# Will this change to a Trainium2 kernel pass its check?

The kernel runs 3 model parts in a row (electra, cnx2, lstm) on the 8 cores of one Trainium2 chip. It is written with Tile and Bass and kept as a source tree under src/, which a build step joins into one file. The check builds it, runs it in the instruction-level simulator with the race detector on, and compares the outputs with a reference. The source before the change passes.

## The change

~~~diff
--- a/src/cnx2/ffn.py
+++ b/src/cnx2/ffn.py
@@ -1,15 +1,12 @@
 from concourse import mybir
 from concourse.alu_op_type import AluOpType as Op
 from src.cnx2.config import COL, HK, KT, MT, OWN, PAD, POS, WIN
-from src.common.pe import zero
 from src.common.views import windows
 Act = mybir.ActivationFunctionType
 UP = ((3, 0), (3, 1), (0, 0))
 def up(env, s, b):
     nc, a, pe, act, dve = env.nc, env.arena, s.pe, s.act, s.dve
-    s.need(nc.tensor, f"c_wup{b}", "ones", "zeros")
-    for k in range(KT if b == 0 else 0):
-        zero(env, s.take((k // 2, k % 2)))
+    s.need(nc.tensor, f"c_wup{b}")
     ps = [s.take(bank)[:, PAD:PAD + POS] for bank in UP]
     hall = [a[f"c_hall{h}"][:].rearrange("p r (k t) -> p r k t", k=HK) for h in range(2)]
     def part(m, h):
--- a/src/cnx2/layer.py
+++ b/src/cnx2/layer.py
@@ -1,6 +1,7 @@
 from src.cnx2 import conv, ffn, finish, prepare, response
 from src.common.exchange import Mail
-from src.common.pe import spin
+from src.common.pe import linger, spin
+BANKS = tuple((k // 2, k % 2) for k in range(6))
 def run(env, s, loads, work):
     h_mail, y_mail = ([Mail(env, f"c_{n}{h}", renew=h == 1) for h in range(2)] for n in "hy")
     z_mail = Mail(env, "c_z", renew=True)
@@ -19,9 +20,13 @@
         if b == 0:
             prepare.diagonals(env, s, 1, 0, 3)
         pause(3 * b, h_mail[1])
-        spin(env, s, (1, 0), 3)
+        first, then = (BANKS[0:3], BANKS[3:6]) if b == 0 else (BANKS[2:3], ())
+        for bank in first:
+            spin(env, s, bank, 1)
         s.need(env.nc.tensor, f"c_wup{b}")
-        spin(env, s, (1, 0), 2)
+        for bank in then:
+            spin(env, s, bank, 1)
+        linger(env, s, (1, 0), (h_mail[0].sent, h_mail[0].sent.n), 1)
         ffn.up(env, s, b)
         response.share(env, s, b, z_mail)
         pause(3 * b + 1, z_mail)
@@ -35,7 +40,8 @@
         pause(3 * b + 2, y_mail[1])
         if b == 0:
             prepare.diagonals(env, s, 1, 5, 7)
-        spin(env, s, (3, 1), 3)
+        spin(env, s, (3, 1), 3 if b == 0 else 1)
+        linger(env, s, (3, 1), (y_mail[0].sent, y_mail[0].sent.n), 1)
         finish.add(env, s, b == 1)
     for h in range(2):
         s.need(env.nc.gpsimd, f"c_y1{h}")
--- a/src/common/pe.py
+++ b/src/common/pe.py
@@ -1,11 +1,11 @@
-def zero(env, bank):
-    a = env.arena
-    return env.nc.tensor.matmul(bank, lhsT=a["ones"][:], rhs=a["zeros"][:], start=True, stop=True)
 def spin(env, s, bank, n):
     a, ps = env.arena, s.take(bank)
     for _ in range(n):
         for j in range(4):
             env.nc.tensor.matmul(ps[32 * j:32 * j + 32, :], lhsT=a["ones"][:, 0:32], rhs=a["zeros"][:], start=True, stop=True)
+def linger(env, s, bank, sent, n):
+    sent[0].hold(env.nc.tensor, sent[1])
+    spin(env, s, bank, n)
 def transpose(env, out, src, ident):
     return env.nc.tensor.matmul(out, lhsT=src, rhs=ident, start=True, stop=True)
 
--- a/src/electra/rows.py
+++ b/src/electra/rows.py
@@ -3,7 +3,7 @@
 from src.cnx2 import prepare
 from src.common import columns, norm
 from src.common.constants import edge_masks
-from src.common.pe import spin
+from src.common.pe import linger, spin
 from src.electra.config import D, EPS, HEADS, KEEP
 Act = mybir.ActivationFunctionType
 HALF = D // 2
@@ -53,6 +53,7 @@
         cols = slice(HALF * half, HALF * half + HALF)
         nc.tensor.matmul(bank[half], lhsT=a["ident"][0:KEEP, 0:KEEP], rhs=a["e_res"][:, cols], start=True, stop=False)
         nc.tensor.matmul(bank[half], lhsT=a["ones"][0:1, 0:KEEP], rhs=a["e_rows"][0:1, 0, cols], start=False, stop=False)
+    linger(env, s, (3, 1), s.board["e_mix_sent"][0], 3)
     s.need(nc.tensor, "e_mixR")
     for half in range(2):
         for h in range(HEADS):
--- /dev/null
+++ b/src/lstm/last.py
@@ -0,0 +1,105 @@
+from concourse import mybir
+from concourse.alu_op_type import AluOpType as Op
+from src.common.exchange import Mail
+from src.common.pe import linger, transpose
+from src.lstm.config import SLOTS, UNITS
+from src.lstm.post import HALF, Post
+Act = mybir.ActivationFunctionType
+BLOCK = 64
+class Last(Post):
+    banks = {"project": (0, 0), "flip": (0, 1), "up": (0, 0), "turn": ((1, 1), (0, 1), (1, 1)), "down": ((3, 0), (2, 0), (2, 1)), "total": ((3, 1), (0, 0))}
+    root = "act"
+    def __init__(self, *args):
+        super().__init__(*args)
+        self.second = Mail(self.env, "l_x2")
+    def share_x(self):
+        a, env, r, i = self.a, self.env, self.r, self.ring
+        x, xT = self.X(), a["l_xT"][:, i, :, :].rearrange("p h r -> p (h r)")
+        half = lambda mail, h: mail.send(env, x[:, 6 * h:6 * h + 6, :], xT[:, r * h:r * h + r], "repeat", "R (k q) f -> S (q R) k f", k=6, q=16)
+        self.need(self.nc.gpsimd, "xT", "st")
+        half(self.x_mail, 0)
+        m = self.x_mail.send(env, a["l_stall"][0:r, i, :, :], a["l_st"][0:r, i, :], "repeat", "R p f -> S p R f")
+        self.note("x", (self.x_mail.arrived, m))
+        self.note("x_sent", (self.x_mail.sent, self.x_mail.sent.n))
+        self.note("xb", (self.second.arrived, half(self.second, 1)))
+    def up(self, first, end):
+        a, nc, s, bank, x = self.a, self.nc, self.s, self.banks["up"], self.X()
+        if first == 0:
+            self.scale()
+            linger(self.env, s, (1, 0), s.board[f"x_sent{self.g}"][0], 2)
+        else:
+            self.need(nc.tensor, "xb")
+        self.need(nc.tensor, "x")
+        ps = (s.take(bank) if first == 0 else a.banks[bank[0]][:, bank[1], :])[0:self.r, 0:384]
+        for k in range(first, end):
+            mm = nc.tensor.matmul(ps, lhsT=x[:, k, :], rhs=a["l_wmup"][:, k, :], start=k == 0, stop=k == SLOTS - 1)
+        if end == SLOTS:
+            self.note("up", (s.pe, s.pe(mm)))
+            s.done(s.pe, s.pe.n, "l_X", "l_wmup")
+    def finish(self):
+        a, nc, s, r, i = self.a, self.nc, self.s, self.r, self.ring
+        ps, mv = a.banks[self.banks["up"][0]][0:r, self.banks["up"][1], :], a["l_mv"][0:r, i, :]
+        cols = [slice(128 * m, 128 * m + 128) for m in range(3)]
+        self.need(nc.vector, "up", "scale")
+        s.need(nc.vector, "l_sums")
+        z = []
+        for c in cols:
+            zf = s.dve(nc.vector.scalar_tensor_tensor(out=a["l_zf"][0:r, c], in0=a["l_sums"][0:r, c], scalar=mv[:, 0:1], in1=ps[:, c], op0=Op.mult, op1=Op.add))
+            s.dve.hold(nc.vector, zf)
+            z.append(s.dve(nc.vector.tensor_scalar_mul(a["l_z"][0:r, i, c], a["l_zf"][0:r, c], mv[:, 2:3])))
+        s.give(self.banks["up"], s.dve, zf)
+        hid = [self.hidden(m, cols[m], z[m]) for m in range(2)]
+        self.env.stream.hold(nc.tensor, "l_wmdown")
+        banks = [s.take(bank)[0:r, :] for bank in self.banks["down"]]
+        for m in range(3):
+            if m == 1:
+                hid.append(self.hidden(2, cols[2], z[2]))
+            s.act.hold(nc.tensor, hid[m])
+            w = a["l_wmdown"][:, m, :].rearrange("p (s n f) -> p n s f", s=8, n=3)
+            for n in range(3):
+                mm = nc.tensor.matmul(banks[n].rearrange("p (s f) -> p s f", s=8), lhsT=a["l_hid"][:, i, m, 0:r], rhs=w[:, n], start=m == 0, stop=m == 2)
+                if m == 2:
+                    self.leave(n, banks[n], s.pe(mm))
+        s.done(s.pe, s.pe.n, "l_hid", "l_wmdown", "l_z", "ident")
+        s.done(s.act, s.act.n, "l_hid", "l_bmup", "l_psend")
+        s.done(s.dve, s.dve.n, "l_z", "l_zf", "l_mv", "l_sums", "l_psend")
+    def hidden(self, m, cols, z):
+        a, nc, s, r, bank = self.a, self.nc, self.s, self.r, self.banks["turn"][m]
+        ps = s.take(bank)[:, 0:r]
+        s.dve.hold(nc.tensor, z)
+        s.pe.hold(nc.scalar, s.pe(transpose(self.env, ps, a["l_z"][0:r, self.ring, cols], a["ident"][0:r, 0:r])))
+        s.need(nc.scalar, "l_bmup")
+        h = s.act(nc.scalar.activation(a["l_hid"][:, self.ring, m, 0:r], ps, Act.Relu, bias=a["l_bmup"][:, m:m + 1]))
+        s.give(bank, s.act, h)
+        return h
+    def leave(self, n, ps, mark):
+        a, nc, s, r = self.a, self.nc, self.s, self.r
+        out = a["l_psend"][0:r, self.ring, 512 * n:512 * n + 512]
+        if n == 1:
+            s.pe.hold(nc.scalar, mark)
+            line, m = s.act, s.act(nc.scalar.activation(out, ps, Act.Copy))
+        else:
+            s.pe.hold(nc.vector, mark)
+            line, m = s.dve, s.dve(nc.vector.tensor_copy(out=out, in_=ps))
+        s.give(self.banks["down"][n], line, m)
+        line.hold(nc.gpsimd, m)
+        dst = a["l_precv"][0:r, self.g, :, BLOCK * n:BLOCK * n + BLOCK]
+        self.note("precv", (self.p_mail.arrived, self.p_mail.send(self.env, dst, out, "rearrange", "R p (S f) -> S p R f")))
+    def total(self):
+        a, nc, s, g, r = self.a, self.nc, self.s, self.g, self.r
+        linger(self.env, s, (1, 0), (self.p_mail.sent, self.p_mail.sent.n), 1)
+        self.need(nc.tensor, "precv")
+        for h, bank in enumerate(self.banks["total"]):
+            c = slice(HALF * h, HALF * h + HALF)
+            ps = s.take(bank)[0:r, 0:HALF]
+            self.bias(ps, "l_bmd", c)
+            for k in range(8):
+                mm = nc.tensor.matmul(ps, lhsT=a["ident"][0:r, 0:r], rhs=a["l_precv"][0:r, g, k, c], start=False, stop=k == 7)
+            s.pe.hold(nc.vector, s.pe(mm))
+            m = s.dve(nc.vector.tensor_tensor(out=a["l_own"][0:r, self.ring, c], in0=ps, in1=a["l_xo"][0:r, g, c], op=Op.add))
+            s.dve.hold(nc.gpsimd, m)
+            arrived = self.o_mail.send(self.env, a[f"l_out{g}"][0:r, :, c], a["l_own"][0:r, self.ring, c], "repeat", "R p f -> S p R f")
+        s.done(self.o_mail.arrived, arrived, f"l_out{g}")
+        s.done(s.pe, s.pe.n, "l_precv", "ident", "l_bmd", "ones")
+        s.done(s.dve, s.dve.n, "l_own", "l_xo")
+
--- a/src/lstm/layer.py
+++ b/src/lstm/layer.py
@@ -1,21 +1,22 @@
 from concourse import mybir
 from src.common import tables
 from src.common.exchange import Mail
-from src.common.pe import spin
+from src.common.pe import linger, spin
 from src.electra import leave
 from src.lstm import prepare, rows
 from src.lstm.config import STEPS, TILES
+from src.lstm.last import Last
 from src.lstm.post import Post
 from src.lstm.recur import Recurrence
 Act = mybir.ActivationFunctionType
 FILL = {
-    0: "rows 0, spin 4", 1: "rows 1, columns, spin 3", 2: "rows 2, bias, gain 0 6", 3: "sums 0 6, gain 6 12", 4: "0.project, spin 2, 0.flip",
-    5: "0.up 0 6, sums 6 9", 6: "sums 9 12, 0.up 6 12", 7: "0.turn, spin 1, 0.down 0 1", 8: "1.project, spin 2, 1.flip",
-    9: "0.down 2, 1.up 0 5", 10: "1.up 5 12", 11: "1.turn, 2.project 0, 1.down 0",
+    0: "rows 0, spin 6", 1: "rows 1, columns, spin 6", 2: "rows 2, bias, gain 0 6, spin 2", 3: "sums 0 6, gain 6 12, spin 2", 4: "0.project, spin 2, 0.flip",
+    5: "sums 6 12, spin 2", 6: "0.up 0 12", 7: "0.turn, spin 1, 0.down 0 1", 8: "0.down 2, 1.project", 9: "1.flip, spin 5", 10: "0.total, spin 3",
+    11: "1.up 0 6, 2.project 0",
 }
-LEE = {1: "y0", 2: "y0", 3: "y0", 4: "y0", 5: "0.share_x", 9: "1.share_x", 10: "0.share_parts"}
-TAIL = """2.project 1, 0.total, 0.share_out, 2.flip, 2.share_x, sqrt, 1.down 1 2, 1.share_parts, 2.up 0 12, 2.turn, 2.down 0 1 2,
-    2.share_parts, 1.total, 1.share_out, 2.total, 2.share_out"""
+LEE = {1: "y0", 2: "y0", 3: "y0", 4: "y0", 5: "0.share_x", 9: "0.share_parts", 10: "1.share_x", 11: "0.share_out"}
+TAIL = """2.project 1, 1.up 6 9, 2.flip, 2.share_x, sqrt, 1.up 9 12, spin 3, 1.turn, 1.down 0, 2.up 0 6, 1.down 1, 2.up 6 12, 1.down 2, 1.share_parts,
+    2.finish, 1.total, 1.share_out, 2.total"""
 RESIDUAL = {1: 0, 2: 1, 7: 2}
 STORES = {6: "e_y0all", 7: "l_y1r"}
 class Stages:
@@ -44,7 +45,7 @@
 def run(env, s, behind_y1, loads):
     env.stream.issue(s, behind_y1, gate=s.board["y1_sent"][0])
     mails = {n: Mail(env, f"l_{n}") for n in ("x0", "x1", "p0", "p1", "p2", "o0", "o1", "o2")}
-    posts = [Post(env, s, g, steps, mails[f"x{g % 2}"], mails[f"p{g}"], mails[f"o{g}"], g == len(TILES) - 1) for g, steps in enumerate(TILES)]
+    posts = [(Last if g == 2 else Post)(env, s, g, steps, mails[f"x{g % 2}"], mails[f"p{g}"], mails[f"o{g}"]) for g, steps in enumerate(TILES)]
     rec, y0 = Recurrence(env, s), leave.Share(env)
     stages = Stages(env, s, posts, y0)
     tables.warm(env, s, Act.Sigmoid)
@@ -83,6 +84,8 @@
         rec.gates_x(i + 1)
     rec.share(i)
     stages(FILL[i])
+    if i + 1 < STEPS:
+        linger(env, s, (1, 0), (rec.mails[i % 2].sent, rec.mails[i % 2].sent.n), 1)
     if i in RESIDUAL:
         posts[RESIDUAL[i]].residual()
 
--- a/src/lstm/post.py
+++ b/src/lstm/post.py
@@ -6,11 +6,11 @@
 Act = mybir.ActivationFunctionType
 HALF = UNITS // 2
 RINGS = {"project": (3, 1), "flip": (2, 0), "up": (3, 0), "turn": (2, 1), "down": ((3, 0), (2, 0), (2, 1)), "total": (3, 1)}
-LAST = {"project": (0, 0), "flip": (0, 1), "up": (1, 0), "turn": (1, 1), "down": ((0, 0), (0, 1), (1, 0)), "total": (1, 1)}
 class Post:
-    def __init__(self, env, s, g, steps, x_mail, p_mail, o_mail, last):
-        self.env, self.s, self.g, self.a, self.nc, self.steps, self.last = env, s, g, env.arena, env.nc, steps, last
-        self.r, self.ring, self.banks = BATCH * len(steps), g % 2, LAST if last else RINGS
+    banks, root = RINGS, "pool"
+    def __init__(self, env, s, g, steps, x_mail, p_mail, o_mail):
+        self.env, self.s, self.g, self.a, self.nc, self.steps = env, s, g, env.arena, env.nc, steps
+        self.r, self.ring = BATCH * len(steps), g % 2
         self.x_mail, self.p_mail, self.o_mail = x_mail, p_mail, o_mail
     def note(self, key, *marks):
         self.s.note(f"{key}{self.g}", *marks)
@@ -31,10 +31,10 @@
         if rows.start:
             self.s.pool.hold(self.nc.gpsimd, self.s.pool.n)
         self.s.done(self.s.pool, self.s.pool.n, "l_xres")
-    def bias(self, ps, name):
+    def bias(self, ps, name, cols=slice(0, UNITS)):
         a = self.a
         self.env.stream.hold(self.nc.tensor, name)
-        self.nc.tensor.matmul(ps, lhsT=a["ones"][0:1, 0:ps.shape[0]], rhs=a[name][:], start=True, stop=False)
+        self.nc.tensor.matmul(ps, lhsT=a["ones"][0:1, 0:ps.shape[0]], rhs=a[name][:, cols], start=True, stop=False)
     def keep(self, step):
         a, s, k = self.a, self.s, BATCH * self.steps.index(step)
         if k == 0:
@@ -106,9 +106,8 @@
     def scale(self):
         a, nc, s, r, i = self.a, self.nc, self.s, self.r, self.ring
         self.need(nc.vector, "x")
-        root = "act" if self.last else "pool"
-        m = norm.row_scale(self.env, s, a["l_stall"][0:r, i, :, :].rearrange("p r f -> p (r f)"), 8, a["l_mv"][0:r, i, :], EPS, root=root)
-        self.note("scale", (s.dve if root == "act" else s.pool, m))
+        m = norm.row_scale(self.env, s, a["l_stall"][0:r, i, :, :].rearrange("p r f -> p (r f)"), 8, a["l_mv"][0:r, i, :], EPS, root=self.root)
+        self.note("scale", (s.dve if self.root == "act" else s.pool, m))
         s.done(s.dve, s.dve.n, "l_stall", "l_mv")
         s.done(s.pool, s.pool.n, "l_mv", "half")
         s.done(s.act, s.act.n, "l_mv")
~~~

## Review

The diff replaces the last post group by a class Last in src/lstm/last.py that inherits from Post and overrides stages. Which methods of Post does Last keep, and which marks and banks do they use? This look reads the first part of src/lstm/post.py, named in the diff.

~~~text
$ cat -n src/lstm/post.py | sed -n '1,80p'
1	from concourse import bass, mybir
2	from concourse.alu_op_type import AluOpType as Op
3	from src.common import norm
4	from src.common.pe import transpose
5	from src.lstm.config import BATCH, EPS, MID, SLOTS, UNITS, weight_slot
6	Act = mybir.ActivationFunctionType
7	HALF = UNITS // 2
8	RINGS = {"project": (3, 1), "flip": (2, 0), "up": (3, 0), "turn": (2, 1), "down": ((3, 0), (2, 0), (2, 1)), "total": (3, 1)}
9	LAST = {"project": (0, 0), "flip": (0, 1), "up": (1, 0), "turn": (1, 1), "down": ((0, 0), (0, 1), (1, 0)), "total": (1, 1)}
10	class Post:
11	    def __init__(self, env, s, g, steps, x_mail, p_mail, o_mail, last):
12	        self.env, self.s, self.g, self.a, self.nc, self.steps, self.last = env, s, g, env.arena, env.nc, steps, last
13	        self.r, self.ring, self.banks = BATCH * len(steps), g % 2, LAST if last else RINGS
14	        self.x_mail, self.p_mail, self.o_mail = x_mail, p_mail, o_mail
15	    def note(self, key, *marks):
16	        self.s.note(f"{key}{self.g}", *marks)
17	    def need(self, engine, *keys):
18	        self.s.need(engine, *(f"{key}{self.g}" for key in keys))
19	    def before(self, key, engine, n=1):
20	        if self.g >= n:
21	            self.s.need(engine, f"{key}{self.g - n}")
22	    def residual(self):
23	        a, g, r, row = self.a, self.g, self.r, BATCH * self.steps[0]
24	        rows = slice(row % 128, row % 128 + r)
25	        src = a["l_y1r"][rows, row // 128, bass.ds(self.env.pid["pool"] % 4 * UNITS, UNITS)]
26	        self.s.need(self.nc.gpsimd, f"l_y1r{row // 128}")
27	        self.before("xo_made", self.nc.gpsimd, 2)
28	        if rows.start:
29	            self.s.pool.hold(self.nc.gpsimd, self.s.pool.n)
30	        self.note("xres", (self.s.pool, self.s.pool(self.nc.gpsimd.tensor_copy(out=a["l_xres"][0:r, self.ring, :], in_=src))))
31	        if rows.start:
32	            self.s.pool.hold(self.nc.gpsimd, self.s.pool.n)
33	        self.s.done(self.s.pool, self.s.pool.n, "l_xres")
34	    def bias(self, ps, name):
35	        a = self.a
36	        self.env.stream.hold(self.nc.tensor, name)
37	        self.nc.tensor.matmul(ps, lhsT=a["ones"][0:1, 0:ps.shape[0]], rhs=a[name][:], start=True, stop=False)
38	    def keep(self, step):
39	        a, s, k = self.a, self.s, BATCH * self.steps.index(step)
40	        if k == 0:
41	            self.before("kept_read", self.nc.vector)
42	        m = s.dve(self.nc.vector.tensor_copy(out=a["l_tr"][:, :, k:k + BATCH], in_=a["l_hT"][:, step + 1, :].rearrange("p (c b) -> p c b", b=BATCH)))
43	        self.note("kept", (s.dve, m))
44	        s.done(s.dve, m, "l_tr", "l_hT")
45	    def project(self, part=None):
46	        a, nc, s, g, r = self.a, self.nc, self.s, self.g, self.r
47	        bank, xo = self.banks["project"], a["l_xo"][0:r, g, :]
48	        ps = (a.banks[bank[0]][:, bank[1], :] if part else s.take(bank))[:, 0:UNITS]
49	        if part:
50	            out, h = ps[r - BATCH:r, :], lambda c: a["l_hT"][:, self.steps[-1] + 1, BATCH * c:BATCH * c + BATCH]
51	        else:
52	            n = r if part is None else r - BATCH
53	            out, h = ps[0:n, :], lambda c: a["l_tr"][:, c, 0:n]
54	            self.need(nc.tensor, "kept")
55	        self.env.stream.hold(nc.tensor, "l_wo")
56	        self.bias(out, "l_bo")
57	        for c in range(SLOTS):
58	            mm = nc.tensor.matmul(out, lhsT=h(c), rhs=a["l_wo"][:, weight_slot(c), :], start=False, stop=c == SLOTS - 1)
59	        m = s.pe(mm)
60	        self.note("kept_read", (s.pe, m))
61	        if part == 0:
62	            return
63	        s.pe.hold(nc.vector, m)
64	        self.need(nc.vector, "xres")
65	        self.before("flipped", nc.vector, 2)
66	        self.before("x_sent", nc.vector, 2)
67	        x = [s.dve(nc.vector.tensor_tensor(out=out, in0=ps[0:r, :], in1=a["l_xres"][0:r, self.ring, :], op=Op.add)) for out in (a["l_xs"][0:r, self.ring, :], xo)]
68	        s.give(bank, s.dve, x[1])
69	        self.note("xs", (s.dve, x[0]))
70	        self.note("xo_made", (s.dve, x[1]))
71	        s.dve.hold(nc.vector, x[1])
72	        st = s.dve(nc.vector.bn_stats(out=a["l_st"][0:r, self.ring, :], in_=xo))
73	        self.note("st", (s.dve, st))
74	        s.done(s.pe, m, "l_hT", "l_tr", "l_wo", "l_bo", "ones")
75	        s.done(s.dve, st, "l_xres", "l_xo", "l_st", "l_xs")
76	    def flip(self):
77	        a, nc, s, r = self.a, self.nc, self.s, self.r
78	        ps, xs = s.take(self.banks["flip"]), a["l_xs"][0:r, self.ring, :]
79	        self.need(nc.tensor, "xs")
80	        for h in range(2):
~~~

Lines 10-75 show __init__, residual, bias, keep and project; Last extends __init__ by a second Mail and inherits the other four, and project holds bank (0, 0) from part 0 until the give at line 68. finish is not shown there. How do the old flip, share_x, up and turn order their sends and their banks? The read goes on in the same file.

~~~text
$ cat -n src/lstm/post.py | sed -n '80,159p'
80	        for h in range(2):
81	            mm = transpose(self.env, ps[0:HALF, r * h:r * h + r], xs[:, HALF * h:HALF * h + HALF], a["ident"][0:r, 0:r])
82	        m = s.pe(mm)
83	        self.note("flipped", (s.pe, m))
84	        s.pe.hold(nc.scalar, m)
85	        self.before("x_sent", nc.scalar, 2)
86	        out = a["l_xT"][:, self.ring, :, :].rearrange("p h r -> p (h r)")[:, 0:2 * r]
87	        c = s.act(nc.scalar.activation(out, ps[0:HALF, 0:2 * r], Act.Copy))
88	        s.give(self.banks["flip"], s.act, c)
89	        self.note("xT", (s.act, c))
90	        s.done(s.pe, m, "l_xs", "ident")
91	        s.done(s.act, c, "l_xT")
92	    def X(self):
93	        return self.a["l_X"][:, self.ring, :, :].rearrange("p s r -> p (s r)")[:, 0:SLOTS * self.r].rearrange("p (s r) -> p s r", s=SLOTS)
94	    def share_x(self):
95	        a, env, nc, mail, r, i = self.a, self.env, self.nc, self.x_mail, self.r, self.ring
96	        self.need(nc.gpsimd, "st")
97	        self.need(nc.gpsimd, "xT")
98	        mail.send(env, a["l_stall"][0:r, i, :, :], a["l_st"][0:r, i, :], "repeat", "R p f -> S p R f")
99	        x, xT = self.X(), a["l_xT"][:, i, :, :].rearrange("p h r -> p (h r)")
100	        for h in range(2):
101	            m = mail.send(env, x[:, 6 * h:6 * h + 6, :], xT[:, r * h:r * h + r], "repeat", "R (k q) f -> S (q R) k f", k=6, q=16)
102	        self.note("x", (mail.arrived, m))
103	        self.note("x_sent", (mail.sent, mail.sent.n))
104	        if self.g:
105	            mail.close(self.s, ["l_X", "l_stall"], ["l_xT", "l_st"])
106	    def scale(self):
107	        a, nc, s, r, i = self.a, self.nc, self.s, self.r, self.ring
108	        self.need(nc.vector, "x")
109	        root = "act" if self.last else "pool"
110	        m = norm.row_scale(self.env, s, a["l_stall"][0:r, i, :, :].rearrange("p r f -> p (r f)"), 8, a["l_mv"][0:r, i, :], EPS, root=root)
111	        self.note("scale", (s.dve if root == "act" else s.pool, m))
112	        s.done(s.dve, s.dve.n, "l_stall", "l_mv")
113	        s.done(s.pool, s.pool.n, "l_mv", "half")
114	        s.done(s.act, s.act.n, "l_mv")
115	    def up(self, first, end):
116	        a, nc, s, r, i, bank, ks = self.a, self.nc, self.s, self.r, self.ring, self.banks["up"], range(first, end)
117	        if first == 0:
118	            self.scale()
119	        ps = (s.take(bank) if ks[0] == 0 else a.banks[bank[0]][:, bank[1], :])[0:r, 0:MID]
120	        self.need(nc.tensor, "x")
121	        s.need(nc.tensor, "l_wmup")
122	        x = self.X()
123	        for k in ks:
124	            mm = nc.tensor.matmul(ps, lhsT=x[:, k, :], rhs=a["l_wmup"][:, k, :], start=k == 0, stop=k == SLOTS - 1)
125	        if ks[-1] != SLOTS - 1:
126	            return
127	        m = s.pe(mm)
128	        s.pe.hold(nc.vector, m)
129	        self.need(nc.vector, "scale")
130	        s.need(nc.vector, "l_sums")
131	        self.before("turned", nc.vector, 2)
132	        z, mv = a["l_zf"][0:r, :], a["l_mv"][0:r, i, :]
133	        m2 = s.dve(nc.vector.scalar_tensor_tensor(out=z, in0=a["l_sums"][0:r, :], scalar=mv[:, 0:1], in1=ps, op0=Op.mult, op1=Op.add))
134	        s.give(self.banks["up"], s.dve, m2)
135	        s.dve.hold(nc.vector, m2)
136	        z = s.dve(nc.vector.tensor_scalar_mul(a["l_z"][0:r, i, :], z, mv[:, 2:3]))
137	        self.note("z", (s.dve, z))
138	        s.done(s.pe, m, "l_X", "l_wmup")
139	        s.done(s.dve, z, "l_z", "l_zf", "l_mv", "l_sums")
140	    def turn(self):
141	        a, nc, s, r, i = self.a, self.nc, self.s, self.r, self.ring
142	        ps = s.take(self.banks["turn"])[:, 0:3 * r].rearrange("p (m r) -> p m r", m=3)
143	        self.need(nc.tensor, "z")
144	        for m in range(3):
145	            mm = transpose(self.env, ps[:, m, :], a["l_z"][0:r, i, 128 * m:128 * m + 128], a["ident"][0:r, 0:r])
146	        mark = s.pe(mm)
147	        self.note("turned", (s.pe, mark))
148	        s.pe.hold(nc.scalar, mark)
149	        s.need(nc.scalar, "l_bmup")
150	        self.before("hid_read", nc.scalar, 2)
151	        for m in range(3):
152	            h = s.act(nc.scalar.activation(a["l_hid"][:, i, m, 0:r], ps[:, m, :], Act.Relu, bias=a["l_bmup"][:, m:m + 1]))
153	            self.note(f"hid{m}_", (s.act, h))
154	        s.give(self.banks["turn"], s.act, h)
155	        s.done(s.pe, mark, "l_z", "ident")
156	        s.done(s.act, h, "l_hid", "l_bmup")
157	    def down(self, *ns):
158	        a, nc, s, r, i = self.a, self.nc, self.s, self.r, self.ring
159	        self.env.stream.hold(nc.tensor, "l_wmdown")
~~~

The lines up to 159 left the rest of down and the later stages open. How does the rest of src/lstm/post.py share the parts and add the total, and which marks do those stages note that Last does not note? This is the remainder of the class that Last inherits from.

~~~text
$ cat -n src/lstm/post.py | sed -n '160,225p'
160	        for e in (nc.scalar, nc.vector):
161	            self.before("p_sent", e, 2)
162	        for n in ns:
163	            bank = self.banks["down"][n]
164	            ps = s.take(bank)[0:r, :]
165	            for m in range(3):
166	                self.need(nc.tensor, f"hid{m}_")
167	                mm = nc.tensor.matmul(ps, lhsT=a["l_hid"][:, i, m, 0:r], rhs=a["l_wmdown"][:, m, 512 * n:512 * n + 512], start=m == 0, stop=m == 2)
168	            m = s.pe(mm)
169	            out = a["l_psend"][0:r, i, 512 * n:512 * n + 512]
170	            if n == 1:
171	                s.pe.hold(nc.scalar, m)
172	                mark = (s.act, s.act(nc.scalar.activation(out, ps, Act.Copy)))
173	            else:
174	                s.pe.hold(nc.vector, m)
175	                mark = (s.dve, s.dve(nc.vector.tensor_copy(out=out, in_=ps)))
176	            self.note(f"part{n}_", mark)
177	            s.give(bank, *mark)
178	        self.note("hid_read", (s.pe, m))
179	        s.done(s.pe, s.pe.n, "l_hid", "l_wmdown")
180	        s.done(s.act, s.act.n, "l_psend")
181	        s.done(s.dve, s.dve.n, "l_psend")
182	    def share_parts(self):
183	        r = self.r
184	        for n in range(3):
185	            self.need(self.nc.gpsimd, f"part{n}_")
186	        m = self.p_mail.send(self.env, self.a["l_precv"][0:r, self.g, :, :], self.a["l_psend"][0:r, self.ring, :], "rearrange", "R p (S f) -> S p R f")
187	        self.note("precv", (self.p_mail.arrived, m))
188	        self.s.done(self.p_mail.arrived, m, "l_precv")
189	        self.note("p_sent", (self.p_mail.sent, self.p_mail.sent.n))
190	        self.s.done(self.p_mail.sent, self.p_mail.sent.n, "l_psend")
191	    def total(self):
192	        a, nc, s, g, r = self.a, self.nc, self.s, self.g, self.r
193	        ps = s.take(self.banks["total"])[0:r, 0:UNITS]
194	        self.bias(ps, "l_bmd")
195	        self.need(nc.tensor, "precv")
196	        for k in range(8):
197	            mm = nc.tensor.matmul(ps, lhsT=a["ident"][0:r, 0:r], rhs=a["l_precv"][0:r, g, k, :], start=False, stop=k == 7)
198	        m = s.pe(mm)
199	        s.pe.hold(nc.vector, m)
200	        self.before("o_sent", nc.vector, 2)
201	        self.note("own", (s.dve, s.dve(nc.vector.tensor_tensor(out=a["l_own"][0:r, self.ring, :], in0=ps, in1=a["l_xo"][0:r, g, :], op=Op.add))))
202	        s.give(self.banks["total"], s.dve, s.dve.n)
203	        s.done(s.pe, m, "l_precv", "ident", "l_bmd", "ones")
204	        s.done(s.dve, s.dve.n, "l_own", "l_xo")
205	    def share_out(self):
206	        r = self.r
207	        self.need(self.nc.gpsimd, "own")
208	        m = self.o_mail.send(self.env, self.a[f"l_out{self.g}"][0:r, :, :], self.a["l_own"][0:r, self.ring, :], "repeat", "R p f -> S p R f")
209	        self.s.done(self.o_mail.arrived, m, f"l_out{self.g}")
210	        self.note("o_sent", (self.o_mail.sent, self.o_mail.sent.n))
211	        self.s.done(self.o_mail.sent, self.o_mail.sent.n, "l_own")
212	    def store(self):
213	        row = BATCH * self.steps[0]
214	        self.nc.sync.dma_start(out=self.env.outs[2][row:row + self.r, :], in_=self.a[f"l_out{self.g}"][0:self.r, :, :].rearrange("p r f -> p (r f)"))
~~~

The printed lines show that Post guards l_psend with p_sent at line 161 and l_own with o_sent at line 200, while the diff's leave and total have no such wait; total also drops share_out's l_own mark. What do Mail.send and its counters order, and where does exchange.py define them? The listing covers src/common/exchange.py, named by the import in the diff.

~~~text
$ grep -rnE '^' src/common/exchange.py
1:from src.common.lines import Line
2:ARRIVED = 16
3:class Mail:
4:    def __init__(self, env, name, renew=False):
5:        self.name, self.renew, self.outs = name, renew, []
6:        self.arrived = Line(env.tc, f"{name}_in", ARRIVED, fresh=True)
7:        env.transfers.append(self.arrived)
8:        self.own(env)
9:    def own(self, env):
10:        self.sent = Line(env.tc, f"{self.name}_out{len(self.outs) or ''}", env.nc.gpsimd.remote_dma_broadcast_local_sem_inc)
11:        self.outs.append(self.sent)
12:        env.transfers.append(self.sent)
13:    def send(self, env, dst, src, kind, pattern, **sizes):
14:        if self.renew and self.sent.n:
15:            self.own(env)
16:        env.nc.gpsimd.remote_dma_broadcast_einops(dst, src, self.arrived.sem, self.sent.sem, sizes=sizes or None, **{kind: pattern})
17:        self.arrived.n += ARRIVED
18:        self.sent.n += self.sent.step
19:        return self.arrived.n
20:    def close(self, s, dst, src):
21:        s.done(self.arrived, self.arrived.n, *dst)
22:        for sent in self.outs:
23:            s.done(sent, sent.n, *src)
24:def hello(env, s):
25:    a, mail = env.arena, Mail(env, "hello")
26:    s.need(env.nc.gpsimd, "half")
27:    mail.send(env, a["hello"][:].rearrange("p (r f) -> p r f", f=1), a["half"][0:1, 0:1], "repeat", "R p f -> S p R f")
28:    mail.close(s, ["hello"], ["half"])
~~~

The question on p_sent and o_sent is open. In what order does src/lstm/layer.py issue the stages, the shares and the stores around groups 0 and 2, and does a stage or a store wait for o0? The file is named in the diff.

~~~text
$ cat -n src/lstm/layer.py | sed -n '20,99p'
20	STORES = {6: "e_y0all", 7: "l_y1r"}
21	class Stages:
22	    def __init__(self, env, s, posts, y0):
23	        self.env, self.s, self.posts, self.share = env, s, posts, y0
24	    def __call__(self, names):
25	        for name, *args in (n.split() for n in names.split(",") if n.strip()):
26	            tile, _, what = name.rpartition(".")
27	            getattr(self.posts[int(tile)] if tile else self, what)(*map(int, args))
28	    def spin(self, n):
29	        spin(self.env, self.s, (1, 0), n)
30	    def rows(self, t):
31	        rows.turn(self.env, self.s, t)
32	    def columns(self):
33	        prepare.mlp_columns(self.env, self.s)
34	    def bias(self):
35	        prepare.mlp_bias(self.env, self.s)
36	    def gain(self, a, b):
37	        prepare.mlp_gain(self.env, self.s, range(a, b))
38	    def sums(self, a, b):
39	        prepare.mlp_sums(self.env, self.s, range(a, b), (2, 1))
40	    def sqrt(self):
41	        tables.warm(self.env, self.s, Act.Sqrt)
42	    def y0(self):
43	        self.share.quarter(self.s)
44	def run(env, s, behind_y1, loads):
45	    env.stream.issue(s, behind_y1, gate=s.board["y1_sent"][0])
46	    mails = {n: Mail(env, f"l_{n}") for n in ("x0", "x1", "p0", "p1", "p2", "o0", "o1", "o2")}
47	    posts = [Post(env, s, g, steps, mails[f"x{g % 2}"], mails[f"p{g}"], mails[f"o{g}"], g == len(TILES) - 1) for g, steps in enumerate(TILES)]
48	    rec, y0 = Recurrence(env, s), leave.Share(env)
49	    stages = Stages(env, s, posts, y0)
50	    tables.warm(env, s, Act.Sigmoid)
51	    rows.gather(env, s)
52	    for i in range(STEPS):
53	        step(env, s, rec, posts, i, stages)
54	        env.stream.issue(s, loads[i] if i < len(loads) else [], gate=(s.dve, rec.copied))
55	        if i in STORES:
56	            s.done(s.dve, rec.copied, STORES[i])
57	    rec.close()
58	    rec.mails[(STEPS - 1) % 2].arrived.hold(env.nc.tensor, rec.arrived[STEPS])
59	    stages(TAIL)
60	    s.settle(env.nc.scalar, *(p.o_mail.arrived for p in posts), y0.mail.arrived)
61	    return posts
62	def step(env, s, rec, posts, i, stages):
63	    nc = env.nc
64	    if i == 0:
65	        env.stream.hold(nc.tensor, "l_bin", "l_wback")
66	        s.need(nc.tensor, "l_start", "l_win")
67	        rec.bias(0)
68	        rec.gates_h(0, stop=False)
69	        s.need(nc.tensor, "y1t_first0")
70	        rec.gates_x(0, range(0, 3))
71	        s.need(nc.tensor, "y1t_first1")
72	        rec.ready = s.pe(rec.gates_x(0, range(3, 6), stop=True))
73	        s.need(nc.tensor, "y1t")
74	    else:
75	        rec.gates_h(i)
76	        for e in (nc.vector, nc.gpsimd):
77	            rec.mails[(i - 1) % 2].arrived.hold(e, rec.arrived[i])
78	        next(p for p in posts if i - 1 in p.steps).keep(i - 1)
79	        stages(LEE.get(i, ""))
80	    rec.cell(i)
81	    if i + 1 < STEPS:
82	        rec.bias(i + 1)
83	        rec.gates_x(i + 1)
84	    rec.share(i)
85	    stages(FILL[i])
86	    if i in RESIDUAL:
87	        posts[RESIDUAL[i]].residual()
~~~

Lines 13-19 of exchange.py show that send counts sent and arrived apart; layer.py shows no wait for o0 before line 60. How do Line.hold, need, done and settle work? The import of Line at exchange.py line 1 and the s calls in the diff lead to src/common.

~~~text
$ grep -rnE '^' src/common/lines.py
1:from contextlib import contextmanager
2:class Line:
3:    def __init__(self, tc, name, step=1, fresh=False):
4:        self.sem, self.step, self.n, self.name = tc.alloc_semaphore(name, fresh=fresh), step, 0, name
5:    def __call__(self, inst):
6:        inst.then_inc(self.sem, self.step)
7:        self.n += self.step
8:        return self.n
9:    def hold(self, engine, mark):
10:        engine.wait_ge(self.sem, mark)
11:class Section:
12:    def __init__(self, env, done):
13:        self.env, self.done_at, self.board, self.credit, self.settled = env, done, {}, {}, set()
14:        self.pe, self.act, self.dve, self.pool = env.lines
15:    def done(self, line, mark, *names):
16:        whole = [self.env.arena[n][:] if isinstance(n, str) else self.env.arena.pair_of(n) for n in names]
17:        self.done_at.setdefault((line.sem, mark), []).extend(whole)
18:    def settle(self, engine, *keep):
19:        last, kept = {}, {line.sem.num for line in (*self.env.lines, *keep)}
20:        for line in self.env.transfers:
21:            if line.n and line.sem.num not in kept:
22:                last[line.sem.num] = (line.sem, line.n)
23:                self.settled.add(line.sem.num)
24:        for sem, mark in self.env.stream.ends():
25:            last[sem.num] = (sem, mark)
26:        for sem, mark in last.values():
27:            engine.wait_ge(sem, mark)
28:        dropped = [self.done_at.pop(key) for key in list(self.done_at) if key[0].num in last]
29:        listed = {t.tensor.name for tensors in self.done_at.values() for t in tensors}
30:        bare = {t.tensor.name: t for tensors in dropped for t in tensors if t.tensor.name not in listed}
31:        self.done_at.setdefault((self.pe.sem, self.pe.n), []).extend(bare.values())
32:    def close_lines(self):
33:        for line in (*self.env.lines, *self.env.transfers):
34:            if line.n and line.sem.num not in self.settled:
35:                self.done_at.setdefault((line.sem, line.n), [])
36:    def note(self, name, *marks):
37:        self.board[name] = marks
38:    def need(self, engine, *names):
39:        for name in names:
40:            for line, mark in self.board[name]:
(59 lines in all)
~~~

Where are l_own, l_psend, p_sent, o_sent, l_X, l_stall, e_mix_sent and the transfers list set or read over the whole of src/, so that the lost done marks and the lost waits in Last can be judged?

~~~text
$ grep -rnE 'l_own|l_psend|p_sent|o_sent|l_X"|l_stall"|e_mix_sent|transfers|"l_out|"l_hid"|"l_xT"|"l_zf"' src
src/electra/layer.py:10:    issue(s, loads.third(env) + behind_mix(), gate=s.board["e_mix_sent"][0])
src/electra/attend.py:93:    s.note("e_mix_sent", (mail.sent, mail.sent.n))
src/common/lines.py:20:        for line in self.env.transfers:
src/common/lines.py:33:        for line in (*self.env.lines, *self.env.transfers):
src/common/env.py:10:        self.transfers = []
src/common/exchange.py:7:        env.transfers.append(self.arrived)
src/common/exchange.py:12:        env.transfers.append(self.sent)
src/lstm/plan.py:15:    ("l_staged", (27, 128), BF16), ("l_y1r", (128, 3, 768), BF16), ("l_tr", (128, SLOTS, ROWS), BF16), ("l_X", (128, 2, SLOTS, ROWS), BF16), ("l_z", (128, 2, MID), BF16), ("l_sums", (128, MID), F32), ("l_zf", (128, MID), F32),
src/lstm/plan.py:16:    ("l_hid", (128, 2, 3, ROWS), BF16), ("l_xT", (UNITS // 2, 2, 2, ROWS), BF16), ("l_xs", (128, 2, UNITS), BF16),
src/lstm/plan.py:20:    ("l_st", (128, 2, 6), F32), ("l_stall", (128, 2, 8, 6), F32), ("l_mv", (128, 2, 8), F32),
src/lstm/plan.py:21:    ("l_psend", (128, 2, H), BF16), ("l_precv", (128, 3, 8, UNITS), BF16),
src/lstm/plan.py:22:    ("l_own", (128, 2, UNITS), BF16),
src/lstm/plan.py:24:STORED = [(f"l_out{g}", (128, 8, UNITS), BF16) for g in range(3)]
src/lstm/post.py:86:        out = a["l_xT"][:, self.ring, :, :].rearrange("p h r -> p (h r)")[:, 0:2 * r]
src/lstm/post.py:91:        s.done(s.act, c, "l_xT")
src/lstm/post.py:93:        return self.a["l_X"][:, self.ring, :, :].rearrange("p s r -> p (s r)")[:, 0:SLOTS * self.r].rearrange("p (s r) -> p s r", s=SLOTS)
src/lstm/post.py:98:        mail.send(env, a["l_stall"][0:r, i, :, :], a["l_st"][0:r, i, :], "repeat", "R p f -> S p R f")
src/lstm/post.py:99:        x, xT = self.X(), a["l_xT"][:, i, :, :].rearrange("p h r -> p (h r)")
src/lstm/post.py:105:            mail.close(self.s, ["l_X", "l_stall"], ["l_xT", "l_st"])
src/lstm/post.py:110:        m = norm.row_scale(self.env, s, a["l_stall"][0:r, i, :, :].rearrange("p r f -> p (r f)"), 8, a["l_mv"][0:r, i, :], EPS, root=root)
src/lstm/post.py:112:        s.done(s.dve, s.dve.n, "l_stall", "l_mv")
src/lstm/post.py:132:        z, mv = a["l_zf"][0:r, :], a["l_mv"][0:r, i, :]
src/lstm/post.py:138:        s.done(s.pe, m, "l_X", "l_wmup")
src/lstm/post.py:139:        s.done(s.dve, z, "l_z", "l_zf", "l_mv", "l_sums")
src/lstm/post.py:152:            h = s.act(nc.scalar.activation(a["l_hid"][:, i, m, 0:r], ps[:, m, :], Act.Relu, bias=a["l_bmup"][:, m:m + 1]))
src/lstm/post.py:156:        s.done(s.act, h, "l_hid", "l_bmup")
src/lstm/post.py:161:            self.before("p_sent", e, 2)
src/lstm/post.py:167:                mm = nc.tensor.matmul(ps, lhsT=a["l_hid"][:, i, m, 0:r], rhs=a["l_wmdown"][:, m, 512 * n:512 * n + 512], start=m == 0, stop=m == 2)
src/lstm/post.py:169:            out = a["l_psend"][0:r, i, 512 * n:512 * n + 512]
src/lstm/post.py:179:        s.done(s.pe, s.pe.n, "l_hid", "l_wmdown")
src/lstm/post.py:180:        s.done(s.act, s.act.n, "l_psend")
src/lstm/post.py:181:        s.done(s.dve, s.dve.n, "l_psend")
src/lstm/post.py:186:        m = self.p_mail.send(self.env, self.a["l_precv"][0:r, self.g, :, :], self.a["l_psend"][0:r, self.ring, :], "rearrange", "R p (S f) -> S p R f")
src/lstm/post.py:189:        self.note("p_sent", (self.p_mail.sent, self.p_mail.sent.n))
src/lstm/post.py:190:        self.s.done(self.p_mail.sent, self.p_mail.sent.n, "l_psend")
src/lstm/post.py:200:        self.before("o_sent", nc.vector, 2)
src/lstm/post.py:201:        self.note("own", (s.dve, s.dve(nc.vector.tensor_tensor(out=a["l_own"][0:r, self.ring, :], in0=ps, in1=a["l_xo"][0:r, g, :], op=Op.add))))
src/lstm/post.py:204:        s.done(s.dve, s.dve.n, "l_own", "l_xo")
src/lstm/post.py:208:        m = self.o_mail.send(self.env, self.a[f"l_out{self.g}"][0:r, :, :], self.a["l_own"][0:r, self.ring, :], "repeat", "R p f -> S p R f")
src/lstm/post.py:209:        self.s.done(self.o_mail.arrived, m, f"l_out{self.g}")
(43 lines in all)
~~~

The order of the recurrence bears on whether linger on rec.mails and the share order cover the reuse of ring 0. Which banks and counters does src/lstm/recur.py use? The class is imported in the layer hunk of the diff.

~~~text
$ grep -rnE '^' src/lstm/recur.py
1:from concourse import mybir
2:from concourse.alu_op_type import AluOpType as Op
3:from src.common.arena import BF16
4:from src.common.exchange import Mail
5:from src.lstm.config import BATCH, CT, SLOTS, STEPS, V, XK, weight_slot
6:Act = mybir.ActivationFunctionType
7:G = 4 * V
8:class Recurrence:
9:    def __init__(self, env, s):
10:        self.env, self.s, self.mails = env, s, [Mail(env, f"l_h{i}", renew=True) for i in range(2)]
11:        self.arrived = {}
12:    def bank(self, i):
13:        return self.env.arena.banks[0][:, i % 2, 0:G]
14:    def gates(self, i, lhs, w, slots, start=False, stop=False):
15:        ps = self.bank(i)
16:        for c in slots:
17:            for j in range(CT):
18:                mm = self.env.nc.tensor.matmul(ps[BATCH * j:BATCH * j + BATCH, :].rearrange("p (g v) -> p g v", g=4), lhsT=lhs(c),
19:                                               rhs=w(c)[:, :, V * j:V * j + V], start=start and c == 0, stop=stop and c == slots[-1])
20:        return mm
21:    def bias(self, i):
22:        a = self.env.arena
23:        self.s.take((0, i % 2))
24:        return self.gates(i, lambda c: a["ones"][0:1, 0:BATCH], lambda c: a["l_bin"][:], [0], start=True)
25:    def gates_x(self, i, slots=range(XK), stop=False):
26:        a = self.env.arena
27:        return self.gates(i, lambda c: a["y1t"][:, c, BATCH * i:BATCH * i + BATCH], lambda c: a["l_win"][:, c, :, :], slots, stop=stop)
28:    def gates_h(self, i, stop=True):
29:        a, nc = self.env.arena, self.env.nc
30:        if i in self.arrived:
31:            self.mails[(i - 1) % 2].arrived.hold(nc.tensor, self.arrived[i])
32:        mm = self.gates(i, lambda c: a["l_hT"][:, i, BATCH * c:BATCH * c + BATCH], lambda c: a["l_wback"][:, weight_slot(c), :, :], range(SLOTS), stop=stop)
33:        self.ready = self.s.pe(mm) if stop else None
34:    def cell(self, i):
35:        s, nc, a = self.s, self.env.nc, self.env.arena
36:        ps, gc, m2 = self.bank(i), a["l_gc"], a["l_m"]
37:        iff = a["l_if"][:, i % 2, :]
38:        s.pe.hold(nc.scalar, self.ready)
39:        s.act(nc.scalar.activation(gc[:, 0:V], ps[:, 2 * V:3 * V], Act.Tanh))
40:        m = s.act(nc.scalar.activation(iff, ps[:, 0:2 * V], Act.Sigmoid))
(76 lines in all)
~~~

recur.py line 10 gives each repeated send of the recurrence its own sent counter, so linger waits on one send there; lines.py lines 17, 24-31 tie done marks to release and end waits. No printed line orders o0's read of l_own before Last.total. Does the documentation say that remote sends of one queue finish in order?

~~~text
$ grep -rnE 'remote_dma|[Rr]emote DMA|FIFO|in order|broadcast_einops|local_sem' docs
(library or docs, not printed)
~~~

Where does the library define the source read of a remote broadcast and its local semaphore in the race detector?

~~~text
$ grep -rnE 'def remote_dma|local_sem|race_detect|happens.before|vector.clock|join_clock' lib/concourse
(library or docs, not printed)
~~~

The documentation listing did not show that sends finish in order; it points to the docstring of the builder, and the library listing points to bass.py line 811 and to race_detector.pyi line 225. Does the builder's own text around lib/concourse/bass.py line 811 state an order between sends, which decides l_own and l_psend?

~~~text
$ cat -n lib/concourse/bass.py | sed -n '811,870p'
(library or docs, not printed)
~~~

Those bass.py lines hold the signature and the forwarding, and did not show an order between sends. Do the stubs of the library say whether a later send's completion covers an earlier send's read of its source, which is what could stand in for o_sent0 and p_sent0?

~~~text
$ grep -rnE '([Ss]ends?|[Rr]emote|broadcast)\b.*(earlier|in order|same (ring|queue)|overtake|unordered|not ordered|FIFO|reads? (its|their) source|still read|one after)' lib/concourse
(library or docs, not printed)
~~~

The last listing did not show that a later send's completion covers an earlier send's source read, so the order of sends stays open. l_own is the heaviest hazard: post.py line 200 guarded it, and Last.total has no such wait. Does the check report that overwrite?

## Verdict

1. Group 2 becomes Last, with its own finish, leave and total, and sends in smaller pieces.
2. l_z and l_hid, ring 0: the waits at post.py 131 and 150 are gone. finish waits for up2, a PE mark issued after the transposes and matmuls of group 0, so PE order likely covers both.
3. l_psend, ring 0: the p_sent wait at line 161 is gone. Each core issues x2 after 0.share_out, which follows precv0; the arrival of x2 therefore likely implies that the p0 sends ended.
4. Banks: 2.project gives (0, 0) at line 68 before up takes it, and finish gives it before total. The prior users of (3, 1), (2, 0) and (2, 1) give them.
5. Counts: exchange.py 13-19 adds to the counters per send; x, xb and precv wait for final counts. recur.py 10 renews its sent counters. The electra and cnx2 lingers and the PSUM zeroing by spin were not fully read and stay open.
6. l_own, ring 0: share_out of group 0 sends it (line 208), and line 200 made the vector engine wait for o_sent0 through before (19-21). Last.total writes the same ring without that wait. Its vector engine holds only on PE marks, and its linger holds the tensor engine on p2's sent counter; settle at layer.py 60 comes after the tail and leaves the arrival of o0 out of its waits. Ordering by later sends on the same queue was not shown, so this stays open and weighs most. It likely fires as a race between the source read of o0 and the vector write.

Forecast: data race.

## The check

~~~text
tile_stack_electra_cnx2_lstm.py: 42 modules, 1853 lines
E   concourse.bass_interp.WorkerRaceCondition: Worker process crashed during simulation: 2 (exit code 1), 3 (exit code 1), 4 (exit code 1), 6 (exit code 1), 7 (exit code 1), 8 (exit code 1)
E   Worker 2 raised bass_rust.RaceCondition: Single-core race (core 1)
E   WRITE(timed_kernel/l_own_224) without proper synchronization with prior op READ(timed_kernel/l_own_224) that updates l_o0_out to 16, but this WRITE only waited on l_o0_out >= 0. The prior op reads the source of core 1's remote-DMA group 37: 8 of 8 directions arrived; core 1 semaphore 157: arrival value 2, this WRITE is ordered after 0; core 6 semaphore 157: arrival value 6, this WRITE is ordered after 0; core 7 semaphore 157: arrival value 6, this WRITE is ordered after 0; core 3 semaphore 157: arrival value 6, this WRITE is ordered after 0; core 0 semaphore 157: arrival value 6, this WRITE is ordered after 0; core 5 semaphore 157: arrival value 6, this WRITE is ordered after 0; core 2 semaphore 157: arrival value 6, this WRITE is ordered after 0; core 4 semaphore 157: arrival value 8, this WRITE is ordered after 0 (semaphore values counted in increments since the start of the program).
E   Prior Instruction I-3690 :  PL RemoteDMABroadcastHostgenTriggerAnt wait:S[dve]>=232 out=[dt.bfloat16@timed_kernel/l_out0_227_set:[[1536, 128], [1, 1536]]] in=[dt.bfloat16@timed_kernel/l_own_224_set:[[384, 128], [1, 192]]] contiguous_bytes=384 remote_sem=157 remote_sem_name=l_o0_in local_sem_update=SyncUpdate(sync_type='semaphore', id=158, ant_name='l_o0_out', update_mode='sem-add-imm', update_value=16, update_reg=None) src_stride_d=0 src_stride_i=262144 src_stride_j=0 dst_stride_s=384 dst_stride_i=262144 dst_stride_j=0 dim_i=128 dim_j=1 dst_shared=False cce=0 cce_dtype=0 replica_group_size=8 port_peer_only=False  layer=timed_kernel
E   Current Instruction I-4022 : DVE TensorTensor wait:S[pe]>=167 out=[dt.bfloat16@timed_kernel/l_own_224_set:[[384, 128], [1, 96]]] in=[dt.float32@pair3_set+512:[[1024, 128], [1, 96]], dt.float32@timed_kernel/l_xo_218_set+384:[[576, 128], [1, 96]]] op=AluOpType.add  update:S[dve]++1 layer=timed_kernel
E   Prior READ AP: PhysicalAccessPattern(ap=[[384, 128], [1, 192]], offset=0, dtype=dt.bfloat16, dynamic_ap_info=None, memref='timed_kernel/l_own_224', memsetref='timed_kernel/l_own_224_set', shape_register=None, bass_ap=None)
E   Current WRITE AP: PhysicalAccessPattern(ap=[[384, 128], [1, 96]], offset=0, dtype=dt.bfloat16, dynamic_ap_info=None, memref='timed_kernel/l_own_224', memsetref='timed_kernel/l_own_224_set', shape_register=None, bass_ap=None)
E   Shadow view of prior READ:1905
E   Shadow view of current WRITE:2119
E   Prior Instruction Traceback:
E     File "test_sim_stack_electra_cnx2_lstm.py", line 1161, in test_tile_stack_electra_cnx2_lstm
E       _rtest()
E     File "test_sim_stack_electra_cnx2_lstm.py", line 867, in test_tile_stack_electra_cnx2_lstm
E       _ret = tile_stack_electra_cnx2_lstm_kernel(tc, ins, outs)
E     File "src/main.py:13, in tile_stack_electra_cnx2_lstm_kernel
E       schedule__run(common_env__Env(tc, ins, outs))
E     File "src/schedule.py:38, in schedule__run
E       posts = lstm_layer__run(env, s, up[0:4], [up[4:6], up[6:8], *([m] for m in md)])
E     File "src/lstm/layer.py:54, in lstm_layer__run
E       lstm_layer__step(env, s, rec, posts, i, stages)
E     File "src/lstm/layer.py:80, in lstm_layer__step
E       stages(lstm_layer__LEE.get(i, ""))
E     File "src/lstm/layer.py:28, in __call__
E       getattr(self.posts[int(tile)] if tile else self, what)(*map(int, args))
E     File "src/lstm/post.py:207, in share_out
E       m = self.o_mail.send(self.env, self.a[f"l_out{self.g}"][0:r, :, :], self.a["l_own"][0:r, self.ring, :], "repeat", "R p f -> S p R f")
E     File "src/common/exchange.py:16, in send
E       env.nc.gpsimd.remote_dma_broadcast_einops(dst, src, self.arrived.sem, self.sent.sem, sizes=sizes or None, **{kind: pattern})
E     File "concourse/bass.py", line 830, in remote_dma_broadcast_einops
E   Current Instruction Traceback:
E     File "test_sim_stack_electra_cnx2_lstm.py", line 1161, in test_tile_stack_electra_cnx2_lstm
E       _rtest()
E     File "test_sim_stack_electra_cnx2_lstm.py", line 867, in test_tile_stack_electra_cnx2_lstm
E       _ret = tile_stack_electra_cnx2_lstm_kernel(tc, ins, outs)
E     File "src/main.py:13, in tile_stack_electra_cnx2_lstm_kernel
E       schedule__run(common_env__Env(tc, ins, outs))
E     File "src/schedule.py:38, in schedule__run
E       posts = lstm_layer__run(env, s, up[0:4], [up[4:6], up[6:8], *([m] for m in md)])
E     File "src/lstm/layer.py:60, in lstm_layer__run
...
E     File "src/lstm/last.py:99, in total
E       m = s.dve(nc.vector.tensor_tensor(out=a["l_own"][0:r, self.ring, c], in0=ps, in1=a["l_xo"][0:r, g, c], op=lstm_last__Op.add))
E   caused by RuntimeError: in instruction I-4022: OpDebugInfo(OpDebugInfoData { op_name: None, tensorizer_id: None, filename: Some("tile_stack_electra_cnx2_lstm.py"), lineno: Some(1552), bass_funcname: Some("lstm_last__Last.total"), kernel_name: Some("test_tile_stack_electra_cnx2_lstm:timed_kernel"), 
E   (The other workers' errors are in this exception's `raised`, and on stderr.)
1 failed
~~~

## Finding the cause

The check answered the question: it reports a race on l_own between the o0 send of post.py line 207 (208 before the change) and the write of last.py line 99, with l_o0_out needed at 16 and waited for at 0. Does restoring the o_sent wait on the vector engine in Last.total remove it?

The message names WRITE l_own_224, the DVE TensorTensor at src/lstm/last.py line 99, against the READ by the remote send at src/lstm/post.py line 207. Groups 0 and 2 both have ring g % 2 = 0, so Last.total writes the rows and columns that the o0 send reads. That read ends with l_o0_out at 16, and the write waited only for l_o0_out >= 0; its instruction wait is on pe. In Post.total, line 200 held the vector engine on o_sent0 through before with n = 2. The override total in the new file last.py dropped that line. Its linger holds the PE on the sent counter of p2, which did not order the o0 send in the detector's view.

~~~diff
--- a/src/lstm/last.py
+++ b/src/lstm/last.py
@@ -89,6 +89,7 @@
         a, nc, s, g, r = self.a, self.nc, self.s, self.g, self.r
         linger(self.env, s, (1, 0), (self.p_mail.sent, self.p_mail.sent.n), 1)
         self.need(nc.tensor, "precv")
+        self.before("o_sent", nc.vector, 2)
         for h, bank in enumerate(self.banks["total"]):
             c = slice(HALF * h, HALF * h + HALF)
             ps = s.take(bank)[0:r, 0:HALF]
~~~

The race on l_own should disappear, since the vector engine waits for l_o0_out at 16 before both halves of the write. The o0 send is issued before this stage, so a deadlock is unlikely. The kernel likely passes; l_psend is the remaining risk.

~~~text
tile_stack_electra_cnx2_lstm.py: 42 modules, 1854 lines
Relative error of output 0 in the simulator: 4.166e-03
Relative error of output 1 in the simulator: 5.172e-03
Relative error of output 2 in the simulator: 6.189e-03
1 passed
~~~

## Why

Groups 0 and 2 share ring 0 of l_own, because src/lstm/post.py sets the ring to g % 2. The o0 send in Post.share_out reads that ring and raises l_o0_out to 16. For group 2, Post.total held the vector engine on o_sent0 before the write; the override Last.total in src/lstm/last.py dropped that wait. The detector raised RaceCondition: the write at last.py line 99 had waited only for l_o0_out >= 0. Adding only self.before("o_sent", nc.vector, 2) to Last.total made the check pass, which isolates the missing wait. In these runs, group 2's write of l_own raced with the o0 send's read when the vector engine had not waited for o_sent0; the source before the change and the patched version, both with that wait, passed.

Read before the verdict: src/lstm/post.py:1-80, src/lstm/post.py:80-159, src/lstm/post.py:160-225, src/lstm/layer.py:20-99, lib/concourse/bass.py:811-870.
